# Will this change to a Trainium2 kernel pass its check?

The kernel runs 3 model parts in a row (gemma1b, dsv2, olmo1) on the 8 cores of one Trainium2 chip. It is written with Tile and Bass and kept as a source tree under src/, which a build step joins into one file. The check builds it, runs it in the instruction-level simulator with the race detector on, and compares the outputs with a reference. The source before the change passes.

## The change

~~~diff
--- a/src/common/setup.py
+++ b/src/common/setup.py
@@ -1,7 +1,7 @@
 import numpy as np
 from concourse import bass, mybir
 from src.common.arena import BF16, F32, WEIGHT, half
-from src.common.consts import ALU, EPS, FAR, GAINS, LATER, ROWS
+from src.common.consts import ALU, FAR, GAINS, LATER, LOG_EXP, ROWS
 from src.common import tables
 I32 = mybir.dt.int32
 AT = WEIGHT + 138496
@@ -24,6 +24,7 @@
     return t
 def load_first(nc, ins, c, t):
     nc.scalar.dma_start(c.ident32[:], t.tables[:, 0:128])
+    nc.scalar.preload_act_table_set(LOG_EXP)
     for name, (first, rows, _, _) in GAINS.items():
         if first < LATER:
             nc.scalar.dma_start(t.grow[first : first + rows, :], ins[name].rearrange("(r d) -> r d", d=128))
@@ -55,14 +56,9 @@
             dve.up(nc.vector.tensor_scalar(c.gain[:, at : at + count], got[:, at - first : at - first + count], added, factor, ALU.add, ALU.mult))
 def fill_first(nc, lanes, arena, c, t):
     b = arena.banks
-    uses = [c.eps, c.ident, c.ones, c.ident32, c.gain, c.cos1, c.sin1, c.cosq, c.sinq, t.grow, t.own, t.query, b[0], b[2]]
+    uses = [c.ident, c.gain, c.cos1, c.sin1, c.cosq, c.sinq, t.grow, t.own, t.query, b[0], b[2]]
     with lanes.section("setup", uses) as s:
         pe, act, dve = s.pe, s.act, s.dve
-        nc.vector.memset(c.ones[:], 1.0)
-        for i, value in enumerate(EPS):
-            nc.vector.memset(c.eps[:, i : i + 1], value)
-        ident = dve.up(nc.vector.tensor_copy(c.ident[:], c.ident32[:]))
-        nc.tensor.wait_ge(dve.sem, ident)
         rows = pe.up(nc.tensor.transpose(half(b[0])[:, 0:LATER], t.grow[:LATER, :], c.ident[:LATER, :LATER]))
         for i in range(2):
             last = nc.tensor.transpose(half(b[2])[:, 64 * i : 64 * i + 48], t.own[:48, i, :], c.ident[:48, :48])
--- a/src/common/softmax.py
+++ b/src/common/softmax.py
@@ -1,15 +1,20 @@
 from src.common.consts import ACT, ALU
 LOW = -3.0e38
-def rows(nc, s, bank, mask, masked, p, normed, st, ready, scale=1.0):
+def exps(nc, s, groups, scale=1.0):
     act, dve = s.act, s.dve
-    nc.vector.wait_ge(s.pe.sem, ready)
-    top = dve.up(nc.vector.tensor_tensor_reduce(masked, bank, mask, 1.0, LOW, ALU.add, ALU.max, st[:, 0:1]))
-    nc.vector.wait_ge(dve.sem, top)
-    top = dve.up(nc.vector.tensor_scalar(st[:, 1:2], st[:, 0:1], -scale, None, ALU.mult))
-    nc.scalar.wait_ge(dve.sem, top)
-    got = act.up(nc.scalar.activation(p, masked, ACT.Exp, bias=st[:, 1:2], scale=scale, accum_out=st[:, 2:3]))
-    nc.vector.wait_ge(act.sem, got)
-    inv = dve.up(nc.vector.reciprocal(st[:, 3:4], st[:, 2:3]))
-    nc.vector.wait_ge(dve.sem, inv)
-    return dve.up(nc.vector.tensor_scalar(normed, p, st[:, 3:4], None, ALU.mult))
+    tops = []
+    for bank, mask, masked, _, st, ready in groups:
+        nc.vector.wait_ge(s.pe.sem, ready)
+        top = dve.up(nc.vector.tensor_tensor_reduce(masked, bank, mask, 1.0, LOW, ALU.add, ALU.max, st[:, 0:1]))
+        nc.vector.wait_ge(dve.sem, top)
+        tops.append(dve.up(nc.vector.tensor_scalar(st[:, 1:2], st[:, 0:1], -scale, None, ALU.mult)))
+    counts = []
+    for (_, _, masked, p, st, _), top in zip(groups, tops):
+        nc.scalar.wait_ge(dve.sem, top)
+        counts.append(act.up(nc.scalar.activation(p, masked, ACT.Exp, bias=st[:, 1:2], scale=scale)))
+    return counts
+def sums(nc, ones, bank, weights, tiles):
+    for k in range(tiles):
+        last = nc.tensor.matmul(bank, ones[:, :], weights(k), start=k == 0, stop=k == tiles - 1)
+    return last
 
--- a/src/dsv2/mix.py
+++ b/src/dsv2/mix.py
@@ -1,16 +1,24 @@
-from src.common import ffn
+from src.common import ffn, softmax
+from src.common.consts import ALU
 from src.dsv2.config import TILES
 def run(env, m):
-    nc, lanes, c, b = env.nc, env.lanes, env.c, env.banks
-    with lanes.section("dsv2.mix", [m.v, m.pt, m.mix, m.wo, m.part, *b[:6]]) as s:
+    nc, c, b = env.nc, env.c, env.banks
+    with env.lanes.section("dsv2.mix", [m.v, m.pt, m.inv, m.mix, m.wo, m.part, c.ones, *b[:7]]) as s:
         pe, dve = s.pe, s.dve
-        ready = []
+        for h in range(2):
+            total = softmax.sums(nc, c.ones, b[6][:, 256 * h : 256 * h + 256], lambda k: m.pt[:, h, k, :], 2)
+        total = pe.up(total)
         for h in range(2):
             for k in range(2):
                 last = nc.tensor.matmul(b[h][:, :256], m.v[:, k, 128 * h : 128 * h + 128], m.pt[:, h, k, :], start=k == 0, stop=k == 1)
-            full = pe.up(last)
-            nc.vector.wait_ge(pe.sem, full)
-            ready.append(dve.up(nc.vector.tensor_copy(m.mix[:, h, :], b[h][:, :256])))
+            pe.up(last)
+        nc.vector.wait_ge(pe.sem, total)
+        inv = dve.up(nc.vector.reciprocal(m.inv[:].rearrange("p h q -> p (h q)"), b[6][:, :]))
+        nc.vector.wait_ge(dve.sem, inv)
+        ready = []
+        for h in range(2):
+            nc.vector.wait_ge(pe.sem, total + 1 + h)
+            ready.append(dve.up(nc.vector.tensor_tensor(m.mix[:, h, :], b[h][:, :256], m.inv[:, h, :], ALU.mult)))
         ffn.lower(
             nc, s, b[2:6], range(TILES), 2,
             lambda n, k: m.wo[:, k, 128 * n : 128 * n + 128],
--- a/src/dsv2/plan.py
+++ b/src/dsv2/plan.py
@@ -28,8 +28,8 @@
     "t": (A + 47008, [128, 2, 256], F32),
     "sm": (W + 146688, [128, 4, 256], F32),
     "st": (A + 53888, [128, 16], F32),
-    "p": (W + 138496, [128, 4, 256], F32),
-    "pn": (W + 142592, [128, 4, 256], BF16),
+    "p": (W + 138496, [128, 4, 256], BF16),
+    "inv": (W + 140544, [128, 2, 256], F32),
     "pt": (W + 144640, [128, 2, 2, 256], BF16),
     "part": (A + 37088, [128, 8, 16, 32], BF16),
     "sums": (A + 22848, [128, 8, 16, 32], BF16),
--- a/src/dsv2/scores.py
+++ b/src/dsv2/scores.py
@@ -2,21 +2,22 @@
 from src.common.arena import half
 def run(env, m):
     nc, lanes, c, b = env.nc, env.lanes, env.c, env.banks
-    with lanes.section("dsv2.scores", [m.q, m.kn, m.kr, m.sm, m.p, m.pn, m.pt, m.st, c.mask2, c.ident, *b[:6]]) as s:
+    with lanes.section("dsv2.scores", [m.q, m.kn, m.kr, m.sm, m.p, m.pt, m.st, c.mask2, c.ident, *b[:6]]) as s:
         pe, act, dve = s.pe, s.act, s.dve
-        full = []
+        groups = []
         for i in range(4):
             h, q = i // 2, slice(128 * (i % 2), 128 * (i % 2) + 128)
             nc.tensor.matmul(b[i][:, :256], m.q[:, h, q], m.kn[:, h, :], start=True, stop=False)
-            full.append(pe.up(nc.tensor.matmul(b[i][:, :256], m.q[:, 2, q], m.kr[:, h, :], start=False, stop=True)))
+            full = pe.up(nc.tensor.matmul(b[i][:, :256], m.q[:, 2, q], m.kr[:, h, :], start=False, stop=True))
+            groups.append((b[i][:, :256], c.mask2[:, i % 2, :], m.sm[:, i, :], m.p[:, i, :], m.st[:, 2 * i : 2 * i + 2], full))
+        counts = softmax.exps(nc, s, groups)
         for i in range(4):
             h, at = i // 2, 128 * (i % 2)
-            done = softmax.rows(nc, s, b[i][:, :256], c.mask2[:, i % 2, :], m.sm[:, i, :], m.p[:, i, :], m.pn[:, i, :], m.st[:, 4 * i : 4 * i + 4], full[i])
-            nc.tensor.wait_ge(dve.sem, done)
+            nc.tensor.wait_ge(act.sem, counts[i])
             for k in range(2):
-                last = nc.tensor.transpose(half(b[4 + h])[:, 256 * k + at : 256 * k + at + 128], m.pn[:, i, 128 * k : 128 * k + 128], c.ident[:, :])
+                last = nc.tensor.transpose(half(b[4 + h])[:, 256 * k + at : 256 * k + at + 128], m.p[:, i, 128 * k : 128 * k + 128], c.ident[:, :])
             flipped = pe.up(last)
             if i % 2:
-                nc.scalar.wait_ge(pe.sem, flipped)
-                act.up(nc.scalar.copy(m.pt[:, h, :, :].rearrange("p k q -> p (k q)"), half(b[4 + h])[:, :512]))
+                nc.vector.wait_ge(pe.sem, flipped)
+                dve.up(nc.vector.tensor_copy(m.pt[:, h, :, :].rearrange("p k q -> p (k q)"), half(b[4 + h])[:, :512]))
 
--- a/src/gemma1b/entry.py
+++ b/src/gemma1b/entry.py
@@ -1,32 +1,43 @@
 from concourse import bass
 from src.common import norms
 from src.common.arena import half
-from src.common.consts import ALU, gain
+from src.common.consts import ALU, EPS, gain
 from src.gemma1b.config import OWN, TILES, TURN
 def load(nc, ins, m, pid):
     nc.sync.dma_start(m.xo[:OWN, :], ins["gemma1b_x"].rearrange("(j c) d -> c j d", c=8)[bass.ds(pid, 1), :, :].rearrange("o j d -> (o j) d"))
-def run(env, m):
+def root(env, m):
     nc, lanes, c, b = env.nc, env.lanes, env.c, env.banks
-    with lanes.section("gemma.entry", [m.xo, m.xt, m.sq, m.xg, m.rs, m.hmine, c.ident, c.ones, c.gain, c.eps, b[6], b[7]]) as s:
+    with lanes.section("gemma.root", [m.xo, m.xt, m.sq, m.rs, c.ident, c.ident32, c.ones, c.eps, b[6], b[7]]) as s:
         pe, act, dve = s.pe, s.act, s.dve
+        nc.vector.memset(c.ones[:], 1.0)
+        for i, value in enumerate(EPS):
+            nc.vector.memset(c.eps[:, i : i + 1], value)
+        ident = dve.up(nc.vector.tensor_copy(c.ident[:], c.ident32[:]))
+        nc.tensor.wait_ge(dve.sem, ident)
         for k in range(TILES):
             last = nc.tensor.transpose(half(b[6])[:, 48 * k : 48 * k + 48], m.xo[:OWN, 128 * k : 128 * k + 128], c.ident[:OWN, :OWN])
         own = pe.up(last)
-        nc.vector.wait_ge(pe.sem, own)
-        xt = dve.up(nc.vector.tensor_copy(m.xt[:].rearrange("p n t -> p (n t)"), half(b[6])[:, 0:432]))
-        nc.scalar.wait_ge(dve.sem, xt)
-        sq = act.up(norms.squares(nc, m.sq[:], m.xt[:]))
-        nc.vector.wait_ge(dve.sem, xt)
-        xg = dve.up(nc.vector.tensor_tensor(m.xg[:], m.xt[:], norms.over_tokens(gain(c, "gemma1b_g_a"), OWN), ALU.mult))
+        flat = lambda t: t[:].rearrange("p n t -> p (n t)")
+        nc.scalar.wait_ge(pe.sem, own)
+        sq = act.up(norms.squares(nc, flat(m.sq), half(b[6])[:, 0:432]))
+        nc.vector.wait_ge(act.sem, sq)
+        dve.up(nc.vector.tensor_copy(flat(m.xt), half(b[6])[:, 0:432]))
         nc.tensor.wait_ge(act.sem, sq)
         total = pe.up(norms.total(nc, c.ones, b[7][:, :OWN], lambda k: m.sq[:, k, :], TILES))
-        root = norms.root(nc, s, m.rs[:], b[7][:, :OWN], c.eps[:, 0:1], (pe, total))
-        nc.vector.wait_ge(act.sem, root)
+        norms.root(nc, s, m.rs[:], b[7][:, :OWN], c.eps[:, 0:1], (pe, total))
+def run(env, m):
+    nc, lanes, c = env.nc, env.lanes, env.c
+    with lanes.section("gemma.entry", [m.xt, m.xg, m.rs, m.hmine, c.gain]) as s:
+        dve = s.dve
+        xg = dve.up(nc.vector.tensor_tensor(m.xg[:], m.xt[:], norms.over_tokens(gain(c, "gemma1b_g_a"), OWN), ALU.mult))
         nc.vector.wait_ge(dve.sem, xg)
         halves = lambda ap: ap.rearrange("p n (s t) -> p s n t", s=2)
         for i in range(2):
             got = dve.up(nc.vector.tensor_tensor(m.hmine[:, i, :, :], halves(m.xg[:])[:, i, :, :], norms.over_tiles(m.rs[:, TURN * i : TURN * i + TURN], TILES), ALU.mult))
         nc.vector.wait_ge(dve.sem, got)
-        copies = m.hmine[:, 0:2, :, :].rearrange("p s n t -> p (s n t)").unsqueeze(1).to_broadcast([128, 3, 432])
-        dve.up(nc.vector.tensor_copy(m.hmine[:, 2:8, :, :].rearrange("p (r s) n t -> p r (s n t)", r=3), copies))
+        nc.scalar.wait_ge(dve.sem, got)
+        pair = lambda ap: ap.rearrange("p s n t -> p (s n t)")
+        copies = pair(m.hmine[:, 0:2, :, :]).unsqueeze(1).to_broadcast([128, 2, 432])
+        dve.up(nc.vector.tensor_copy(m.hmine[:, 2:6, :, :].rearrange("p (r s) n t -> p r (s n t)", r=2), copies))
+        s.act.up(nc.scalar.copy(pair(m.hmine[:, 6:8, :, :]), pair(m.hmine[:, 0:2, :, :])))
 
--- a/src/gemma1b/mix.py
+++ b/src/gemma1b/mix.py
@@ -1,15 +1,20 @@
-from src.common import ffn
+from src.common import ffn, softmax
+from src.common.consts import ALU
 from src.gemma1b.config import QUERIES as Q, TILES
 def run(env, m):
     nc, b = env.nc, env.banks
-    with env.lanes.section("gemma.mix", [m.v, m.pt, m.mix, m.wo, m.yhead, b[0], b[1], b[3], *b[4:8]]) as s:
+    with env.lanes.section("gemma.mix", [m.v, m.pt, m.inv, m.mix, m.wo, m.yhead, env.c.ones, *b]) as s:
         ready = []
+        total = s.pe.up(softmax.sums(nc, env.c.ones, b[2][:, :Q], lambda i: m.pt[:, i, :], 3))
+        nc.vector.wait_ge(s.pe.sem, total)
+        inv = s.dve.up(nc.vector.reciprocal(m.inv[:], b[2][:, :Q]))
         for part in range(2):
             for i in range(3):
                 last = nc.tensor.matmul(b[part][:, :Q], m.v[:, i, 128 * part : 128 * part + 128], m.pt[:, i, :], start=i == 0, stop=i == 2)
             full = s.pe.up(last)
             nc.vector.wait_ge(s.pe.sem, full)
-            ready.append(s.dve.up(nc.vector.tensor_copy(m.mix[:, part, :], b[part][:, :Q])))
+            nc.vector.wait_ge(s.dve.sem, inv)
+            ready.append(s.dve.up(nc.vector.tensor_tensor(m.mix[:, part, :], b[part][:, :Q], m.inv[:], ALU.mult)))
         ffn.lower(
             nc, s, b[3:8], range(TILES), 2,
             lambda n, k: m.wo[:, k, 128 * n : 128 * n + 128],
--- a/src/gemma1b/plan.py
+++ b/src/gemma1b/plan.py
@@ -26,8 +26,8 @@
     "qrs": (A + 19008, [128, 192], F32),
     "qt": (A + 19776, [128, 2, 192], BF16),
     "sm": (A + 20544, [128, 2, 384], F32),
-    "p": (A + 23616, [128, 2, 384], F32),
-    "pn": (A + 26688, [128, 2, 384], BF16),
+    "p": (A + 23616, [128, 2, 384], BF16),
+    "inv": (A + 25152, [128, 192], F32),
     "pt": (A + 28224, [128, 3, 192], BF16),
     "st": (A + 29376, [128, 16], F32),
     "mix": (A + 29440, [128, 2, 192], BF16),
--- a/src/gemma1b/scores.py
+++ b/src/gemma1b/scores.py
@@ -4,21 +4,15 @@
 ROWS = 2 * OWN
 def run(env, m):
     nc, lanes, c, b = env.nc, env.lanes, env.c, env.banks
-    uses = [m.qt, m.kvall, m.vt, m.v, m.sm, m.p, m.pn, m.pt, m.st, c.mask1, c.ident, *b[:5]]
+    uses = [m.qt, m.kvall, m.vt, m.v, m.sm, m.p, m.pt, m.st, c.mask1, c.ident, *b[:5]]
     with lanes.section("gemma.scores", uses) as s:
         pe, act, dve = s.pe, s.act, s.dve
         ready = []
+        packed = dve.up(nc.vector.tensor_copy(m.vt[:].rearrange("p n (c t) -> p c n t", c=8), m.kvall[:, :, 2:4, :]))
         for g in range(2):
             for part in range(2):
                 last = nc.tensor.matmul(b[g][:ROWS, :384], m.qt[:, part, ROWS * g : ROWS * g + ROWS], m.kvall[:, :, part, :], start=part == 0, stop=part == 1)
-                if g + part == 0:
-                    env.stream.tick()
             ready.append(pe.up(last))
-        packed = dve.up(nc.vector.tensor_copy(m.vt[:].rearrange("p n (c t) -> p c n t", c=8), m.kvall[:, :, 2:4, :]))
-        done = []
-        for g in range(2):
-            st = m.st[:ROWS, 4 * g : 4 * g + 4]
-            done.append(softmax.rows(nc, s, b[g][:ROWS, :384], c.mask1[:ROWS, g, :], m.sm[:ROWS, g, :], m.p[:ROWS, g, :], m.pn[:ROWS, g, :], st, ready[g]))
         nc.tensor.wait_ge(dve.sem, packed)
         for i in range(3):
             for part in range(2):
@@ -26,16 +20,13 @@
         values = pe.up(last)
         nc.scalar.wait_ge(pe.sem, values)
         act.up(nc.scalar.copy(m.v[:].rearrange("p i e -> p (i e)"), half(b[4])[:, :768]))
+        groups = [(b[g][:ROWS, :384], c.mask1[:ROWS, g, :], m.sm[:ROWS, g, :], m.p[:ROWS, g, :], m.st[:ROWS, 2 * g : 2 * g + 2], ready[g]) for g in range(2)]
+        counts = softmax.exps(nc, s, groups)
         for g in range(2):
-            nc.tensor.wait_ge(dve.sem, done[g])
+            nc.tensor.wait_ge(act.sem, counts[g])
             for i in range(3):
-                last = nc.tensor.transpose(half(b[2 + g])[:, ROWS * i : ROWS * i + ROWS], m.pn[:ROWS, g, 128 * i : 128 * i + 128], c.ident[:ROWS, :ROWS])
+                last = nc.tensor.transpose(half(b[2 + g])[:, ROWS * i : ROWS * i + ROWS], m.p[:ROWS, g, 128 * i : 128 * i + 128], c.ident[:ROWS, :ROWS])
             flipped = pe.up(last)
-            dst, src = m.pt[:, :, ROWS * g : ROWS * g + ROWS], half(b[2 + g])[:, 0 : 3 * ROWS].rearrange("p (i q) -> p i q", i=3)
-            if g:
-                nc.vector.wait_ge(pe.sem, flipped)
-                dve.up(nc.vector.tensor_copy(dst, src))
-            else:
-                nc.scalar.wait_ge(pe.sem, flipped)
-                act.up(nc.scalar.copy(dst, src))
+            nc.vector.wait_ge(pe.sem, flipped)
+            dve.up(nc.vector.tensor_copy(m.pt[:, :, ROWS * g : ROWS * g + ROWS], half(b[2 + g])[:, 0 : 3 * ROWS].rearrange("p (i q) -> p i q", i=3)))
 
--- a/src/olmo1/config.py
+++ b/src/olmo1/config.py
@@ -3,6 +3,7 @@
 PAIRS = HEADS * SEQS
 SCALE = 0.088388348
 def cached(pair):
-    h, seq = divmod(pair, SEQS)
-    return seq * HEADS + h
+    h, col = divmod(pair, SEQS)
+    core, token = divmod(col, OWN)
+    return (8 * token + core) * HEADS + h
 
--- a/src/olmo1/mix.py
+++ b/src/olmo1/mix.py
@@ -1,14 +1,21 @@
 from src.common.consts import ALU
 from src.olmo1.config import PAIRS, cached
 def run(env, m):
-    nc, lanes, c, b = env.nc, env.lanes, env.c, env.banks
-    with lanes.section("olmo.mix", [m.v, m.pt, m.vt, m.t, m.mix, b[4], b[5]]) as s:
+    nc, b = env.nc, env.banks
+    with env.lanes.section("olmo.mix", [m.v, m.pt, m.vt, m.t, m.inv, m.mix, b[4], b[5]]) as s:
         pe, dve = s.pe, s.dve
         for pair in range(PAIRS):
             last = nc.tensor.matmul(b[5][:, pair : pair + 1], m.v[:, cached(pair), :], m.pt[:, pair : pair + 1], start=True, stop=True)
         full = pe.up(last)
-        t = dve.up(nc.vector.tensor_tensor(m.t[:], m.vt[:], b[4][:, :PAIRS], ALU.mult))
+        new, past = b[4][:, :PAIRS], b[4][:, 128 : 128 + PAIRS]
+        t = dve.up(nc.vector.tensor_copy(m.inv[:], new))
         nc.vector.wait_ge(dve.sem, t)
+        t = dve.up(nc.vector.tensor_tensor(m.inv[:], m.inv[:], past, ALU.add))
+        dve.up(nc.vector.tensor_tensor(m.t[:], m.vt[:], new, ALU.mult))
+        nc.vector.wait_ge(dve.sem, t)
+        inv = dve.up(nc.vector.reciprocal(m.inv[:], m.inv[:]))
         nc.vector.wait_ge(pe.sem, full)
-        dve.up(nc.vector.tensor_tensor(m.mix[:].rearrange("p h t -> p (h t)"), b[5][:, :PAIRS], m.t[:], ALU.add))
+        t = dve.up(nc.vector.tensor_tensor(m.t[:], m.t[:], b[5][:, :PAIRS], ALU.add))
+        nc.vector.wait_ge(dve.sem, t)
+        dve.up(nc.vector.tensor_tensor(m.mix[:].rearrange("p h t -> p (h t)"), m.t[:], m.inv[:], ALU.mult))
 
--- a/src/olmo1/output.py
+++ b/src/olmo1/output.py
@@ -4,7 +4,7 @@
 def residual(env, m):
     nc, c, b = env.nc, env.c, env.banks
     with env.lanes.section("olmo.residual", [m.res, m.resp, m.x, c.ident, b[4]]) as s:
-        packed = s.dve.up(nc.vector.tensor_copy(m.resp[:].rearrange("p n (t r) -> p r n t", r=8), m.res[:]))
+        packed = s.dve.up(nc.vector.tensor_copy(m.resp[:].rearrange("p n (r t) -> p r n t", r=8), m.res[:]))
         nc.tensor.wait_ge(s.dve.sem, packed)
         for n in range(2):
             last = nc.tensor.transpose(half(b[4])[:SEQS, 128 * n : 128 * n + 128], m.resp[:, n, :], c.ident[:, :])
@@ -23,5 +23,7 @@
 def buffer(env):
     return env.nc.dram_tensor("y2_all", [8, SEQS, 256], BF16)
 def store(env, every, out):
-    env.nc.sync.dma_start(out.rearrange("b (r n) -> r b n", r=8), every[:, :, :])
+    rows = every.rearrange("r (c j) n -> r c j n", c=8)
+    for r in range(8):
+        env.nc.sync.dma_start(out.rearrange("(j c) (r n) -> r c j n", c=8, r=8)[r], rows[r])
 
--- a/src/olmo1/plan.py
+++ b/src/olmo1/plan.py
@@ -21,8 +21,8 @@
     "prod": (A + 16736, [128, 96], F32),
     "s": (A + 17120, [128, 96], F32),
     "st": (A + 17504, [128, 16], F32),
-    "p": (A + 17568, [128, 128], F32),
-    "pn": (A + 18080, [128, 128], BF16),
+    "p": (A + 17568, [128, 128], BF16),
+    "inv": (A + 17824, [128, 96], F32),
     "pt": (A + 18336, [128, 96], BF16),
     "new": (A + 18528, [128, 128], F32),
     "t": (A + 19040, [128, 96], F32),
--- a/src/olmo1/scores.py
+++ b/src/olmo1/scores.py
@@ -1,42 +1,37 @@
+from concourse import mybir
+from src.common.arena import half
 from src.common.consts import ACT, ALU
-from src.common.arena import half
 from src.olmo1.config import PAIRS, SCALE, cached
-from concourse import mybir
-def run(env, m):
-    nc, lanes, c, b = env.nc, env.lanes, env.c, env.banks
-    uses = [m.k, m.qr, m.s, m.st, m.p, m.pn, m.pt, m.new, c.ident, c.ident32, b[0], b[1], b[2], b[3], b[4]]
-    with lanes.section("olmo.scores", uses) as s:
-        pe, act, dve = s.pe, s.act, s.dve
+def products(env, m):
+    nc, c, b = env.nc, env.c, env.banks
+    with env.lanes.section("olmo.products", [m.k, m.qr, m.s, c.ident32, b[0], b[1]]) as s:
         for pair in range(PAIRS):
             last = nc.tensor.matmul(b[0][:, pair : pair + 1], m.k[:, cached(pair), :], m.qr[:, pair : pair + 1], start=True, stop=True)
-        full = pe.up(last)
-        nc.vector.wait_ge(pe.sem, full)
-        copied = dve.up(nc.vector.tensor_copy(m.s[:], b[0][:, :PAIRS]))
-        nc.tensor.wait_ge(dve.sem, copied)
-        rows = pe.up(nc.tensor.transpose(b[1][:PAIRS, :128], m.s[:, :], c.ident32[:, :]))
+        full = s.pe.up(last)
+        nc.vector.wait_ge(s.pe.sem, full)
+        copied = s.dve.up(nc.vector.tensor_copy(m.s[:], b[0][:, :PAIRS]))
+        nc.tensor.wait_ge(s.dve.sem, copied)
+        s.pe.up(nc.tensor.transpose(b[1][:PAIRS, :128], m.s[:, :], c.ident32[:, :]))
+def weights(env, m):
+    nc, b = env.nc, env.banks
+    with env.lanes.section("olmo.weights", [m.st, m.p, m.new, b[1], b[3]]) as s:
+        act, dve = s.act, s.dve
         st = lambda i: m.st[:PAIRS, i : i + 1]
-        nc.vector.wait_ge(pe.sem, rows)
         a = dve.up(nc.vector.reduce_max(st(0), b[1][:PAIRS, :128], axis=mybir.AxisListType.X))
         nc.vector.wait_ge(dve.sem, a)
         a = dve.up(nc.vector.tensor_tensor(st(1), st(0), b[3][:PAIRS, 0:1], ALU.max))
         nc.vector.wait_ge(dve.sem, a)
         a = dve.up(nc.vector.tensor_scalar(st(2), st(1), -SCALE, None, ALU.mult))
         nc.scalar.wait_ge(dve.sem, a)
-        act.up(nc.scalar.activation(m.p[:PAIRS, :], b[1][:PAIRS, :128], ACT.Exp, bias=st(2), scale=SCALE, accum_out=st(3)))
-        e = act.up(nc.scalar.activation(st(4), b[3][:PAIRS, 0:1], ACT.Exp, bias=st(2), scale=SCALE))
-        nc.vector.wait_ge(act.sem, e)
-        a = dve.up(nc.vector.tensor_tensor(st(5), st(3), st(4), ALU.add))
-        nc.vector.wait_ge(dve.sem, a)
-        a = dve.up(nc.vector.reciprocal(st(6), st(5)))
-        nc.vector.wait_ge(dve.sem, a)
-        a = dve.up(nc.vector.tensor_scalar(m.pn[:PAIRS, :], m.p[:PAIRS, :], st(6), None, ALU.mult))
-        nc.tensor.wait_ge(dve.sem, a)
-        flipped = pe.up(nc.tensor.transpose(half(b[2])[:, :PAIRS], m.pn[:PAIRS, :], c.ident[:PAIRS, :PAIRS]))
-        nc.scalar.wait_ge(pe.sem, flipped)
-        act.up(nc.scalar.copy(m.pt[:], half(b[2])[:, :PAIRS]))
-        a = dve.up(nc.vector.tensor_tensor(st(7), st(4), st(6), ALU.mult))
-        nc.vector.wait_ge(dve.sem, a)
-        a = dve.up(nc.vector.tensor_copy(m.new[:PAIRS, :], st(7).to_broadcast([PAIRS, 128])))
-        nc.tensor.wait_ge(dve.sem, a)
-        pe.up(nc.tensor.matmul(b[4][:, :PAIRS], m.new[:PAIRS, :], c.ident32[:PAIRS, :PAIRS], start=True, stop=True))
+        act.up(nc.scalar.activation(m.p[:PAIRS, :], b[1][:PAIRS, :128], ACT.Exp, bias=st(2), scale=SCALE))
+        act.up(nc.scalar.activation(m.new[:PAIRS, :], b[3][:PAIRS, 0:1].to_broadcast([PAIRS, 128]), ACT.Exp, bias=st(2), scale=SCALE))
+def flip(env, m):
+    nc, c, b = env.nc, env.c, env.banks
+    with env.lanes.section("olmo.flip", [m.p, m.pt, m.new, c.ident, c.ident32, c.ones, b[2], b[4]]) as s:
+        flipped = s.pe.up(nc.tensor.transpose(half(b[2])[:, :PAIRS], m.p[:PAIRS, :], c.ident[:PAIRS, :PAIRS]))
+        nc.vector.wait_ge(s.pe.sem, flipped)
+        copied = s.dve.up(nc.vector.tensor_copy(m.pt[:], half(b[2])[:, :PAIRS]))
+        nc.tensor.matmul(b[4][:, :PAIRS], m.new[:PAIRS, :], c.ident32[:PAIRS, :PAIRS], start=True, stop=True)
+        nc.tensor.wait_ge(s.dve.sem, copied)
+        s.pe.up(nc.tensor.matmul(b[4][:, 128 : 128 + PAIRS], c.ones[:, :], m.pt[:, :], start=True, stop=True))
 
--- a/src/olmo1/token.py
+++ b/src/olmo1/token.py
@@ -10,7 +10,7 @@
             for h in range(HEADS):
                 at = PAIRS * (i % 2) + SEQS * h
                 for k in range(TILES):
-                    last = nc.tensor.matmul(bank[:, at : at + SEQS], w[:, k, 128 * h : 128 * h + 128], m.hall[:, :, k, :].rearrange("p c t -> p t c"), start=k == 0, stop=k == TILES - 1)
+                    last = nc.tensor.matmul(bank[:, at : at + SEQS], w[:, k, 128 * h : 128 * h + 128], m.hall[:, :, k, :], start=k == 0, stop=k == TILES - 1)
             if i:
                 full = pe.up(last)
             if i == 1:
--- a/src/schedule.py
+++ b/src/schedule.py
@@ -43,7 +43,7 @@
     with tc.manual_schedule():
         gemma_attention(env, g, d, t)
         gemma_ffn(env, g, d)
-        dsv2_attention(env, d, g)
+        dsv2_attention(env, d, g, o)
         dsv2_out(env, d, g, o)
         d_ffn.first(env, d)
         env.stream.gate()
@@ -57,9 +57,10 @@
     pid = nc.sync.partition_id()
     g_entry.load(nc, env.ins, g, pid)
     setup.load_own(nc, env.ins, env.c, t, pid)
-    stream.run(g_layer.attention_loads(env, g))
-    nc.scalar.preload_act_table_set(LOG_EXP)
+    *first, wo = g_layer.attention_loads(env, g)
+    stream.run(first)
     with Round(tc, [g.hq[:], g.kvall[:], g.ysums[:], g.hall[:]]) as r:
+        g_entry.root(env, g)
         setup.fill_first(nc, env.lanes, env.arena, env.c, t)
         g_entry.run(env, g)
         r.scatter(0, g.hmine[:])
@@ -69,6 +70,7 @@
         setup.mask(nc, env.lanes, env.c, t)
         g_queries.run(env, g)
         stream.gate()
+        stream.batch(*wo)
         stream.run(g_layer.lift_loads(env, g))
         g_scores.run(env, g)
         g_mix.run(env, g)
@@ -88,32 +90,34 @@
     stream.batch(*more["w_kv"])
     stream.batch(*more["w_q"])
     d_ffn.prepare(env, d)
-    stream.batch(d_layer.lift_loads(env, d)[0])
+    stream.batch(*d_layer.lift_loads(env, d)[:2])
     g_ffn.lower(env, g)
-def dsv2_attention(env, d, g):
+def dsv2_attention(env, d, g, o):
     nc, tc, stream = env.nc, env.tc, env.stream
     more = d_layer.lift_loads(env, d)
     with Round(tc, [g.sumsa[:], d.hall[:], d.latall[:]]) as r:
         r.scatter(0, g.parta[:])
         d_layer.pack(env, d)
         nc.scalar.preload_act_table_set(GELU)
-        g_ffn.lift_piece(env, g, 0, 6)
+        g_ffn.lift_piece(env, g, 0, 3)
         nc.scalar.preload_act_table_set(LOG_EXP)
         g_fold.run(env, g, second=False)
         stream.gate()
-        stream.batch(*more[1:3])
+        stream.batch(*more[2:4])
         d_entry.run(env, d)
         r.gather(1, d.h[:])
         d_latent.run(env, d)
         r.gather(2, d.lat[:])
         nc.scalar.preload_act_table_set(GELU)
-        g_ffn.lift_piece(env, g, 6, 7)
+        g_ffn.lift_piece(env, g, 3, 7)
         nc.scalar.preload_act_table_set(LOG_EXP)
         d_queries.run(env, d)
         stream.gate()
-        stream.batch(*more[3:])
+        stream.batch(*more[4:])
         d_ffn.prepare_lower(env, d)
         stream.batch(*d_layer.lower_loads(env, d))
+        stream.batch(*o_layer.loads(env, o)["k0"])
+        stream.batch(*o_layer.loads(env, o)["k1"])
         d_keys.run(env, d)
     d_scores.run(env, d)
     d_mix.run(env, d)
@@ -122,11 +126,12 @@
         r.scatter(0, d.part[:])
         g_ffn.lower_piece(env, g, 0, 9)
         r.scatter(2, g.partb[:])
+        o_cache.run(env, o, 0, 16)
         d_attn_out.run(env, d)
         env.stream.gate()
-        env.stream.batch(*o_layer.loads(env, o)["k0"])
+        env.stream.batch(*o_layer.loads(env, o)["qkv"][:1])
         r.gather(1, d.h[:])
-        o_cache.run(env, o, 0, 24)
+        o_cache.run(env, o, 16, 56)
         g_fold.run(env, g, second=True)
 def tail(env, g, d, o, outs, more):
     nc, tc, stream = env.nc, env.tc, env.stream
@@ -138,7 +143,6 @@
         nc.scalar.preload_act_table_set(LOG_EXP)
         d_fold.run(env, d, second=False)
         stream.gate()
-        stream.batch(*more["qkv"][1:])
         stream.batch(*more["v"])
         stream.batch(*more["wo"])
         o_entry.run(env, o, d.y1t)
@@ -151,11 +155,13 @@
         d_ffn.lift_piece(env, d, 2, 6)
         nc.scalar.preload_act_table_set(LOG_EXP)
         o_token.run(env, o)
-        o_cache.run(env, o, 24, 96)
+        o_cache.run(env, o, 56, 96)
         o_output.residual(env, o)
         d_ffn.lower_piece(env, d, 0, 16)
         r.scatter(3, d.partb[:])
-        o_scores.run(env, o)
+        o_scores.products(env, o)
+        o_scores.weights(env, o)
+        o_scores.flip(env, o)
         o_mix.run(env, o)
         r.gather(2, o.mix[:])
         d_fold.run(env, d, second=True)
~~~

## Review

This look lists the files below src/ so that the places holding memory plans, streams and schedule order can be found. Which files exist there?

~~~text
$ wc -l src/*
    1 src/NAME
  206 src/build.py
   22 src/common/arena.py
   38 src/common/consts.py
   11 src/common/env.py
   39 src/common/exchange.py
   46 src/common/ffn.py
   32 src/common/heads.py
   17 src/common/leave.py
   17 src/common/norms.py
   37 src/common/order.py
  115 src/common/setup.py
   14 src/common/softmax.py
   28 src/common/stream.py
   19 src/common/tables.py
   25 src/dsv2/attn_out.py
    7 src/dsv2/config.py
   18 src/dsv2/entry.py
   41 src/dsv2/ffn.py
   13 src/dsv2/fold.py
   33 src/dsv2/keys.py
   25 src/dsv2/latent.py
   18 src/dsv2/layer.py
   19 src/dsv2/mix.py
   11 src/dsv2/output.py
   47 src/dsv2/plan.py
   26 src/dsv2/queries.py
   21 src/dsv2/scores.py
   41 src/gemma1b/attn_out.py
    8 src/gemma1b/config.py
   31 src/gemma1b/entry.py
   38 src/gemma1b/ffn.py
   26 src/gemma1b/fold.py
   25 src/gemma1b/keys.py
   13 src/gemma1b/layer.py
   18 src/gemma1b/mix.py
   11 src/gemma1b/output.py
   50 src/gemma1b/plan.py
   21 src/gemma1b/queries.py
   40 src/gemma1b/scores.py
   17 src/main.py
   22 src/olmo1/cache.py
    7 src/olmo1/config.py
   24 src/olmo1/entry.py
   10 src/olmo1/layer.py
   13 src/olmo1/mix.py
   26 src/olmo1/output.py
   35 src/olmo1/plan.py
   41 src/olmo1/scores.py
   31 src/olmo1/token.py
  166 src/schedule.py
 1660 total
~~~

The listing shows src/schedule.py with 166 lines as the file that orders the stages. This look reads the schedule. In what order do the stages and weight loads stand there?

~~~text
$ cat -n src/schedule.py | sed -n '1,80p'
1	import src.dsv2.attn_out as d_attn_out
2	import src.dsv2.entry as d_entry
3	import src.dsv2.ffn as d_ffn
4	import src.dsv2.fold as d_fold
5	import src.dsv2.keys as d_keys
6	import src.dsv2.latent as d_latent
7	import src.dsv2.layer as d_layer
8	import src.dsv2.mix as d_mix
9	import src.dsv2.output as d_output
10	import src.dsv2.plan as d_plan
11	import src.dsv2.queries as d_queries
12	import src.dsv2.scores as d_scores
13	import src.gemma1b.attn_out as g_attn_out
14	import src.gemma1b.entry as g_entry
15	import src.gemma1b.ffn as g_ffn
16	import src.gemma1b.fold as g_fold
17	import src.gemma1b.keys as g_keys
18	import src.gemma1b.layer as g_layer
19	import src.gemma1b.mix as g_mix
20	import src.gemma1b.output as g_output
21	import src.gemma1b.plan as g_plan
22	import src.gemma1b.queries as g_queries
23	import src.gemma1b.scores as g_scores
24	import src.olmo1.cache as o_cache
25	import src.olmo1.entry as o_entry
26	import src.olmo1.layer as o_layer
27	import src.olmo1.mix as o_mix
28	import src.olmo1.output as o_output
29	import src.olmo1.plan as o_plan
30	import src.olmo1.scores as o_scores
31	import src.olmo1.token as o_token
32	from src.common import setup
33	from src.common.consts import GELU, LOG_EXP, SILU
34	from src.common.env import Env
35	from src.common.exchange import Round, on_rank0
36	def run(tc, ins, outs, stack):
37	    nc = tc.nc
38	    env = Env(tc, ins, stack)
39	    g = env.arena.lay("gemma", g_plan.TABLE)
40	    d = env.arena.lay("dsv2", d_plan.TABLE)
41	    o = env.arena.lay("olmo", o_plan.TABLE)
42	    t = setup.place(nc, env.arena)
43	    with tc.manual_schedule():
44	        gemma_attention(env, g, d, t)
45	        gemma_ffn(env, g, d)
46	        dsv2_attention(env, d, g)
47	        dsv2_out(env, d, g, o)
48	        d_ffn.first(env, d)
49	        env.stream.gate()
50	        more = o_layer.loads(env, o)
51	        env.stream.batch(*more["k1"])
52	        env.stream.batch(*more["qkv"])
53	        tail(env, g, d, o, outs, more)
54	def gemma_attention(env, g, d, t):
55	    nc, tc, stream = env.nc, env.tc, env.stream
56	    setup.load_first(nc, env.ins, env.c, t)
57	    pid = nc.sync.partition_id()
58	    g_entry.load(nc, env.ins, g, pid)
59	    setup.load_own(nc, env.ins, env.c, t, pid)
60	    stream.run(g_layer.attention_loads(env, g))
61	    nc.scalar.preload_act_table_set(LOG_EXP)
62	    with Round(tc, [g.hq[:], g.kvall[:], g.ysums[:], g.hall[:]]) as r:
63	        setup.fill_first(nc, env.lanes, env.arena, env.c, t)
64	        g_entry.run(env, g)
65	        r.scatter(0, g.hmine[:])
66	        g_keys.run(env, g)
67	        r.gather(1, g.kvo[:])
68	        setup.load_rest(nc, env.ins, env.c, t)
69	        setup.mask(nc, env.lanes, env.c, t)
70	        g_queries.run(env, g)
71	        stream.gate()
72	        stream.run(g_layer.lift_loads(env, g))
73	        g_scores.run(env, g)
74	        g_mix.run(env, g)
75	        r.scatter(2, g.yhead[:])
76	        g_attn_out.run(env, g)
77	        stream.gate()
78	        more = d_layer.attention_loads(env, d)
79	        stream.batch(*more["w_o"], *more["w_lift"])
80	        r.gather(3, g.h2[:])
~~~

The listing gave src/schedule.py 166 lines, so its second half needs a separate look. Which loads and stages follow in dsv2_attention and tail?

~~~text
$ cat -n src/schedule.py | sed -n '81,160p'
81	        setup.fill_rest(nc, env.lanes, env.arena, env.c, t)
82	def gemma_ffn(env, g, d):
83	    stream = env.stream
84	    g_ffn.lift(env, g)
85	    stream.gate()
86	    stream.run(g_layer.lower_loads(env, g))
87	    more = d_layer.attention_loads(env, d)
88	    stream.batch(*more["w_kv"])
89	    stream.batch(*more["w_q"])
90	    d_ffn.prepare(env, d)
91	    stream.batch(d_layer.lift_loads(env, d)[0])
92	    g_ffn.lower(env, g)
93	def dsv2_attention(env, d, g):
94	    nc, tc, stream = env.nc, env.tc, env.stream
95	    more = d_layer.lift_loads(env, d)
96	    with Round(tc, [g.sumsa[:], d.hall[:], d.latall[:]]) as r:
97	        r.scatter(0, g.parta[:])
98	        d_layer.pack(env, d)
99	        nc.scalar.preload_act_table_set(GELU)
100	        g_ffn.lift_piece(env, g, 0, 6)
101	        nc.scalar.preload_act_table_set(LOG_EXP)
102	        g_fold.run(env, g, second=False)
103	        stream.gate()
104	        stream.batch(*more[1:3])
105	        d_entry.run(env, d)
106	        r.gather(1, d.h[:])
107	        d_latent.run(env, d)
108	        r.gather(2, d.lat[:])
109	        nc.scalar.preload_act_table_set(GELU)
110	        g_ffn.lift_piece(env, g, 6, 7)
111	        nc.scalar.preload_act_table_set(LOG_EXP)
112	        d_queries.run(env, d)
113	        stream.gate()
114	        stream.batch(*more[3:])
115	        d_ffn.prepare_lower(env, d)
116	        stream.batch(*d_layer.lower_loads(env, d))
117	        d_keys.run(env, d)
118	    d_scores.run(env, d)
119	    d_mix.run(env, d)
120	def dsv2_out(env, d, g, o):
121	    with Round(env.tc, [d.sums[:], d.hall2[:], g.sumsb[:]]) as r:
122	        r.scatter(0, d.part[:])
123	        g_ffn.lower_piece(env, g, 0, 9)
124	        r.scatter(2, g.partb[:])
125	        d_attn_out.run(env, d)
126	        env.stream.gate()
127	        env.stream.batch(*o_layer.loads(env, o)["k0"])
128	        r.gather(1, d.h[:])
129	        o_cache.run(env, o, 0, 24)
130	        g_fold.run(env, g, second=True)
131	def tail(env, g, d, o, outs, more):
132	    nc, tc, stream = env.nc, env.tc, env.stream
133	    y0, y1, y2 = g_output.buffer(env), d_output.buffer(env), o_output.buffer(env)
134	    with Round(tc, [d.sumsa[:], o.hall[:], o.mixall[:], d.sumsb[:], o.res[:], y0[:], y1[:], y2[:]]) as r:
135	        r.scatter(0, d.parta[:])
136	        nc.scalar.preload_act_table_set(SILU)
137	        d_ffn.lift_piece(env, d, 0, 2)
138	        nc.scalar.preload_act_table_set(LOG_EXP)
139	        d_fold.run(env, d, second=False)
140	        stream.gate()
141	        stream.batch(*more["qkv"][1:])
142	        stream.batch(*more["v"])
143	        stream.batch(*more["wo"])
144	        o_entry.run(env, o, d.y1t)
145	        r.gather(1, o.h[:])
146	        r.scatter(4, d.y1t[:, :, 0:6].rearrange("p (s n) t -> p s n t", s=8))
147	        g_output.rows(env, g)
148	        r.to_rank0(5, g.nat[:48, :])
149	        on_rank0(tc, lambda: g_output.store(env, y0, outs[0]))
150	        nc.scalar.preload_act_table_set(SILU)
151	        d_ffn.lift_piece(env, d, 2, 6)
152	        nc.scalar.preload_act_table_set(LOG_EXP)
153	        o_token.run(env, o)
154	        o_cache.run(env, o, 24, 96)
155	        o_output.residual(env, o)
156	        d_ffn.lower_piece(env, d, 0, 16)
157	        r.scatter(3, d.partb[:])
158	        o_scores.run(env, o)
159	        o_mix.run(env, o)
160	        r.gather(2, o.mix[:])
~~~

Lines 49 to 52 of src/schedule.py, which no hunk touches, still batch k1 and qkv before the tail, while the change adds k0 and k1 batches inside dsv2_attention. What does a batch or a gate do in stream.py?

~~~text
$ cat -n src/common/stream.py | sed -n '1,28p'
1	class Stream:
2	    DEPTH = 8
3	    def __init__(self, tc):
4	        self.tc, self.turn = tc, 0
5	        self.sems = [tc.alloc_semaphore(f"stream{i}") for i in range(self.DEPTH)]
6	        self.pace, self.ticks, self.need = tc.alloc_semaphore("pace"), 0, 0
7	    def tick(self):
8	        self.tc.nc.tensor.nop().then_inc(self.pace, 1)
9	        self.ticks += 1
10	    def gate(self):
11	        self.need = self.ticks
12	    def batch(self, *loads):
13	        sem = self.sems[self.turn % self.DEPTH]
14	        tensors = list({id(load[0]): load[0] for load in loads}.values())
15	        with self.tc.tile_critical(name=f"load{self.turn}", done={(sem, 16 * len(loads)): [t[:] for t in tensors]}):
16	            if self.need:
17	                self.tc.nc.sync.wait_ge(self.pace, self.need)
18	                self.need = 0
19	            for tensor, source, *dst in loads:
20	                self.tc.nc.sync.dma_start(dst[0] if dst else tensor[:], source).then_inc(sem, 16)
21	        self.turn += 1
22	    def run(self, batches):
23	        for loads in batches:
24	            self.batch(*loads)
25	def pieces(tensor, source, cuts, dst=None):
26	    dst = tensor[:] if dst is None else dst
27	    edges = [0, *cuts, source.shape[1]]
28	    return [(tensor, source[:, a:z, :], dst[:, a:z, :]) for a, z in zip(edges, edges[1:])]
~~~

The schedule's second half shows k0 batched at line 127 and qkv[1:] batched at line 141. This look opens the olmo load lists. Which tiles do k0, k1, qkv, v and wo write?

~~~text
$ cat -n src/olmo1/layer.py | sed -n '1,10p'
1	def loads(env, m):
2	    rows = lambda name: env.ins["olmo1_" + name].rearrange("(k p) n -> p k n", p=128)
3	    cache = lambda name: env.ins["olmo1_" + name].rearrange("b h s e -> s (b h) e")
4	    k, wo = cache("k_past"), rows("w_o")
5	    return {
6	        "k0": [(m.k, k[:, :48, :], m.k[:, :48, :])], "k1": [(m.k, k[:, 48:, :], m.k[:, 48:, :])],
7	        "qkv": [(m.wq, rows("w_q")), (m.wk, rows("w_k")), (m.wv, rows("w_v"))],
8	        "v": [(m.v, cache("v_past"))],
9	        "wo": [(m.wo0, wo[:, 0:8, :]), (m.wo1, wo[:, 8:16, :])],
10	    }
~~~

The schedule calls o_cache.run with pair ranges that the change splits anew as 0 to 16, 16 to 56 and 56 to 96. Which rows of the cache does each range read or rewrite?

~~~text
$ cat -n src/olmo1/cache.py | sed -n '1,22p'
1	from src.common.arena import half
2	from src.olmo1.config import PAIRS
3	def run(env, m, first=0, last=PAIRS, banks=(6, 7)):
4	    nc, lanes, c, b = env.nc, env.lanes, env.c, [env.banks[i] for i in banks]
5	    with lanes.section("olmo.cache", [m.k, c.ident, *b]) as s:
6	        pe, act, dve = s.pe, s.act, s.dve
7	        freed = []
8	        for g, at in enumerate(range(first, last, 8)):
9	            bank = half(b[g % len(b)])
10	            if g >= len(b):
11	                line, count = freed[g - len(b)]
12	                nc.tensor.wait_ge(line.sem, count)
13	            for i in range(8):
14	                end = nc.tensor.transpose(bank[:, 128 * i : 128 * i + 128], m.k[:, at + i, :], c.ident[:, :])
15	            full = pe.up(end)
16	            dst = m.k[:, at : at + 8, :].rearrange("p n e -> p (n e)")
17	            if g % 2:
18	                nc.vector.wait_ge(pe.sem, full)
19	                freed.append((dve, dve.up(nc.vector.tensor_copy(dst, bank))))
20	            else:
21	                nc.scalar.wait_ge(pe.sem, full)
22	                freed.append((act, act.up(nc.scalar.copy(dst, bank))))
~~~

The change takes p from float32 to BF16 in the olmo plan, removes pn and adds inv at A + 17824. This look opens the plan before the change. Where do all olmo tiles lie?

~~~text
$ cat -n src/olmo1/plan.py | sed -n '1,35p'
1	from src.common.arena import BF16, F32, WEIGHT as W, WORK as A
2	TABLE = {
3	    "k": (W + 71232, [128, 96, 128], BF16),
4	    "v": (W + 46656, [128, 96, 128], BF16),
5	    "wq": (W + 95808, [128, 16, 256], BF16),
6	    "wk": (W + 104000, [128, 16, 256], BF16),
7	    "wv": (W + 138496, [128, 16, 256], BF16),
8	    "wo0": (W + 112192, [128, 8, 256], BF16),
9	    "wo1": (W + 146688, [128, 8, 256], BF16),
10	    "mean": (A + 11520, [128, 6], F32),
11	    "cen": (A + 11552, [128, 16, 6], F32),
12	    "cg": (A + 11936, [128, 16, 6], F32),
13	    "sq": (A + 12320, [128, 16, 6], BF16),
14	    "rs": (A + 12512, [128, 8], F32),
15	    "h": (A + 12544, [128, 16, 6], BF16),
16	    "hall": (A + 13280, [128, 8, 16, 6], BF16),
17	    "qk": (A + 14816, [128, 192], BF16),
18	    "turned": (A + 15200, [128, 192], F32),
19	    "qr": (A + 15968, [128, 192], BF16),
20	    "vt": (A + 16352, [128, 96], F32),
21	    "prod": (A + 16736, [128, 96], F32),
22	    "s": (A + 17120, [128, 96], F32),
23	    "st": (A + 17504, [128, 16], F32),
24	    "p": (A + 17568, [128, 128], F32),
25	    "pn": (A + 18080, [128, 128], BF16),
26	    "pt": (A + 18336, [128, 96], BF16),
27	    "new": (A + 18528, [128, 128], F32),
28	    "t": (A + 19040, [128, 96], F32),
29	    "mix": (A + 19424, [128, 2, 48], BF16),
30	    "mixall": (A + 52256, [128, 8, 2, 48], BF16),
31	    "res": (A + 30400, [128, 8, 2, 6], BF16),
32	    "resp": (A + 30592, [128, 2, 48], BF16),
33	    "x": (A + 30784, [128, 256], BF16),
34	    "y": (A + 31296, [128, 256], BF16),
35	}
~~~

The olmo plan closes byte overlap for the new inv tile: 17568 + 256 = 17824 and 17824 + 384 = 18208, below pt at 18336. Hazards named: olmo.mix adds into m.t after its product without a wait for it; k1 is loaded a second time after pairs 48 to 55 were rewritten in place. Does one engine order its own accesses?

~~~text
$ grep -rnE 'same[- ]engine|same engine|pipelin|in[- ]order|race detector' docs
(library or docs, not printed)
~~~

The search pointed to docs/trainium-docs/engines/02-vector-engine.md lines 313 to 354, which deal with drain, same-engine reads after writes and held instructions. This look reads that span. Does the read of m.t in olmo.mix count as ordered after its product?

~~~text
$ cat -n docs/trainium-docs/engines/02-vector-engine.md | sed -n '311,366p'
(library or docs, not printed)
~~~

Page 02-vector-engine.md line 325 leaves the semaphore of a same-engine data dependency to the author in raw Bass. It reports stale reads measured on trn2 in the default relaxed ordering mode, between consecutive vector operations without a semaphore; a semaphore, one vector operation between or strict ordering removed each. olmo.mix has a reciprocal between product and addition. This look searches the docs. What pairs on one engine does the detector report?

~~~text
$ grep -rnE 'race detector|intervening|RaceDetector|relaxed ordering' docs
(library or docs, not printed)
~~~

The docs search pointed to docs/trainium-docs/engines/04-gpsimd-engine.md line 145, where the detector's report concerns a Pool instruction that reads, without a wait, partitions which another Q7 core wrote in the Pool instruction before it. This look reads lines 132 to 148. Which unwaited pairs on one engine does that page say are reported?

~~~text
$ cat -n docs/trainium-docs/engines/04-gpsimd-engine.md | sed -n '132,148p'
(library or docs, not printed)
~~~

The rule for the pair in olmo.mix on the vector engine is still to be shown for the detector. This look opens the shared rotary routine, src/common/heads.py, whose length of 32 lines in the listing suggests several vector results at once. Does a passing sequence read a result while the wait in front of it covers an earlier count than that result's?

~~~text
$ cat -n src/common/heads.py | sed -n '1,32p'
1	from src.common.consts import ACT, ALU
2	from src.common.norms import root
3	def squares(nc, s, sq, lo, hi, ready):
4	    counts = []
5	    for i, bank in enumerate((lo, hi)):
6	        nc.scalar.wait_ge(s.pe.sem, ready[i])
7	        counts.append(s.act.up(nc.scalar.activation(sq[:, i, :], bank, ACT.Square)))
8	    return counts
9	def totals(nc, s, ones, bank, sq, counts):
10	    for i in range(2):
11	        nc.tensor.wait_ge(s.act.sem, counts[i])
12	        last = nc.tensor.matmul(bank, ones[:, :], sq[:, i, :], start=i == 0, stop=i == 1)
13	    return s.pe.up(last)
14	def turn(nc, s, lo, hi, gains, cos, sin, prod, counts):
15	    dve = s.dve
16	    nc.vector.wait_ge(s.act.sem, counts[0])
17	    dve.up(nc.vector.scalar_tensor_tensor(prod(0), lo, gains[:, 0:1], cos, ALU.mult, ALU.mult))
18	    dve.up(nc.vector.scalar_tensor_tensor(prod(1), lo, gains[:, 0:1], sin, ALU.mult, ALU.mult))
19	    nc.vector.wait_ge(s.act.sem, counts[1])
20	    first = dve.up(nc.vector.scalar_tensor_tensor(prod(2), hi, gains[:, 1:2], sin, ALU.mult, ALU.mult))
21	    second = dve.up(nc.vector.scalar_tensor_tensor(prod(3), hi, gains[:, 1:2], cos, ALU.mult, ALU.mult))
22	    nc.vector.wait_ge(dve.sem, first)
23	    dve.up(nc.vector.tensor_tensor(prod(0), prod(0), prod(2), ALU.subtract))
24	    nc.vector.wait_ge(dve.sem, second)
25	    return dve.up(nc.vector.tensor_tensor(prod(1), prod(1), prod(3), ALU.add))
26	def finish(nc, s, out, prod, rs, bank, total_count, last, eps):
27	    dve = s.dve
28	    nc.vector.wait_ge(s.act.sem, root(nc, s, rs, bank, eps, (s.pe, total_count)))
29	    nc.vector.wait_ge(dve.sem, last)
30	    for i in range(2):
31	        count = dve.up(nc.vector.tensor_tensor(out[:, i, :], prod(i), rs, ALU.mult))
32	    return count
~~~

heads.py lines 20 to 25 wait for a vector result even with another operation between. Two hazards stay open: m.t in the changed olmo.mix, and k rows 48 to 55 loaded again. Which failure does the check report first?

## Verdict

1. The change normalises after the value products, moves the constant fills into gemma.root, loads olmo k earlier and reorders olmo columns.
2. Memory: olmo p ends at 17568 + 256 = 17824 and inv at 17824 + 384 = 18208, below pt at 18336. Closed.
3. gemma.root: the tensor engine waits for ident, copied after the memsets. Closed likely.
4. olmo.mix before: product into m.t, wait for its count, then addition. Now the vector counts are 1 copy, 2 inv addition, 3 product into m.t, 4 reciprocal, 5 addition reading m.t. Before 5 the last wait on the vector count is for 2, and the wait after it is for the tensor engine's count, so nothing before 5 waits for 3. 02-vector-engine.md line 325 leaves the semaphore of a same-engine data dependency to the author in raw Bass, though one operation between also removed the stale reads measured there on trn2 in the default relaxed ordering mode; heads.py lines 20 to 25 wait even with an operation between. The report at 04-gpsimd-engine.md line 145 concerns Pool instructions and does not settle this pair. Open, likely reported.
5. k1 is loaded in dsv2_attention, cache 16 to 56 rewrites rows 48 to 55, then unchanged schedule line 51 loads rows 48 to 95 again, and the tail starts at 56. Those rows stay untransposed: wrong values if the run finishes.
6. The detector likely stops the run before the comparison, so the race weighs most.

Forecast: data race.

## The check

~~~text
tile_stack_gemma1b_dsv2_olmo1.py: 49 modules, 1532 lines
E   concourse.bass_interp.WorkerRaceCondition: Worker process crashed during simulation: 1 (exit code 1), 2 (exit code 1), 3 (exit code 1), 4 (exit code 1), 5 (exit code 1), 6 (exit code 1), 7 (exit code 1), 8 (exit code 1)
E   Worker 1 raised bass_rust.RaceCondition: Single-core race (core 0)
E   READ(timed_kernel/olmo_t_228) without proper synchronization with prior op WRITE(timed_kernel/olmo_t_228) which is DVE instruction #197, but this READ is only synchronized with DVE instructions through #196.
E   Prior Instruction I-3348 : DVE TensorTensor out=[dt.float32@timed_kernel/olmo_t_228_set:[[96, 128], [1, 96]]] in=[dt.float32@timed_kernel/olmo_vt_220_set:[[96, 128], [1, 96]], dt.float32@bank4_set:[[512, 128], [1, 96]]] op=AluOpType.mult  update:S[lane_dve0]++1 layer=timed_kernel
E   Current Instruction I-3352 : DVE TensorTensor wait:S[lane_pe0]>=39 out=[dt.float32@timed_kernel/olmo_t_228_set:[[96, 128], [1, 96]]] in=[dt.float32@timed_kernel/olmo_t_228_set:[[96, 128], [1, 96]], dt.float32@bank5_set:[[512, 128], [1, 96]]] op=AluOpType.add  update:S[lane_dve0]++1 layer=timed_kernel
E   Prior WRITE AP: PhysicalAccessPattern(ap=[[96, 128], [1, 96]], offset=0, dtype=dt.float32, dynamic_ap_info=None, memref='timed_kernel/olmo_t_228', memsetref='timed_kernel/olmo_t_228_set', shape_register=None, bass_ap=None)
E   Current READ AP: PhysicalAccessPattern(ap=[[96, 128], [1, 96]], offset=0, dtype=dt.float32, dynamic_ap_info=None, memref='timed_kernel/olmo_t_228', memsetref='timed_kernel/olmo_t_228_set', shape_register=None, bass_ap=None)
E   Shadow view of prior WRITE:2274
E   Shadow view of current READ:2274
E   Prior Instruction Traceback:
E     File "test_sim_stack_gemma1b_dsv2_olmo1.py", line 1161, in test_tile_stack_gemma1b_dsv2_olmo1
E       _rtest()
E     File "test_sim_stack_gemma1b_dsv2_olmo1.py", line 867, in test_tile_stack_gemma1b_dsv2_olmo1
E       _ret = tile_stack_gemma1b_dsv2_olmo1_kernel(tc, ins, outs)
E     File "src/main.py:17, in tile_stack_gemma1b_dsv2_olmo1_kernel
E       schedule__run(tc, {name: ap for name, ap in ins.items()}, outs, stack)
E     File "src/schedule.py:53, in schedule__run
E       schedule__tail(env, g, d, o, outs, more)
E     File "src/schedule.py:165, in schedule__tail
E       olmo1_mix__run(env, o)
E     File "src/olmo1/mix.py:14, in olmo1_mix__run
E       dve.up(nc.vector.tensor_tensor(m.t[:], m.vt[:], new, common_consts__ALU.mult))
E   Current Instruction Traceback:
E     File "test_sim_stack_gemma1b_dsv2_olmo1.py", line 1161, in test_tile_stack_gemma1b_dsv2_olmo1
E       _rtest()
E     File "test_sim_stack_gemma1b_dsv2_olmo1.py", line 867, in test_tile_stack_gemma1b_dsv2_olmo1
E       _ret = tile_stack_gemma1b_dsv2_olmo1_kernel(tc, ins, outs)
E     File "src/main.py:17, in tile_stack_gemma1b_dsv2_olmo1_kernel
E       schedule__run(tc, {name: ap for name, ap in ins.items()}, outs, stack)
E     File "src/schedule.py:53, in schedule__run
E       schedule__tail(env, g, d, o, outs, more)
E     File "src/schedule.py:165, in schedule__tail
E       olmo1_mix__run(env, o)
E     File "src/olmo1/mix.py:18, in olmo1_mix__run
E       t = dve.up(nc.vector.tensor_tensor(m.t[:], m.t[:], b[5][:, :olmo1_config__PAIRS], common_consts__ALU.add))
E   caused by RuntimeError: in instruction I-3352: OpDebugInfo(OpDebugInfoData { op_name: None, tensorizer_id: None, filename: Some("tile_stack_gemma1b_dsv2_olmo1.py"), lineno: Some(1073), bass_funcname: Some("olmo1_mix__run"), kernel_name: Some("test_tile_stack_gemma1b_dsv2_olmo1:timed_kernel"), 
E   (The other workers' errors are in this exception's `raised`, and on stderr.)
1 failed
~~~

## Finding the cause

The run reported the m.t read in olmo.mix line 18 against the product of line 14, DVE instruction 197 against 196. The messages do not name the second k1 load. Which batches of olmo loads and which cache ranges does src now hold?

~~~text
$ grep -rnE '"k0"|"k1"|"qkv"|o_cache\.run|o_layer\.loads' src
src/olmo1/layer.py:6:        "k0": [(m.k, k[:, :48, :], m.k[:, :48, :])], "k1": [(m.k, k[:, 48:, :], m.k[:, 48:, :])],
src/olmo1/layer.py:7:        "qkv": [(m.wq, rows("w_q")), (m.wk, rows("w_k")), (m.wv, rows("w_v"))],
src/schedule.py:50:        more = o_layer.loads(env, o)
src/schedule.py:51:        env.stream.batch(*more["k1"])
src/schedule.py:52:        env.stream.batch(*more["qkv"])
src/schedule.py:119:        stream.batch(*o_layer.loads(env, o)["k0"])
src/schedule.py:120:        stream.batch(*o_layer.loads(env, o)["k1"])
src/schedule.py:129:        o_cache.run(env, o, 0, 16)
src/schedule.py:132:        env.stream.batch(*o_layer.loads(env, o)["qkv"][:1])
src/schedule.py:134:        o_cache.run(env, o, 16, 56)
src/schedule.py:158:        o_cache.run(env, o, 56, 96)
~~~

The traceback points to src/olmo1/mix.py lines 14 and 18. This look reads the changed mix file as it now stands. Which waits stand between the product into m.t and the addition that reads it?

~~~text
$ cat -n src/olmo1/mix.py | sed -n '1,21p'
1	from src.common.consts import ALU
2	from src.olmo1.config import PAIRS, cached
3	def run(env, m):
4	    nc, b = env.nc, env.banks
5	    with env.lanes.section("olmo.mix", [m.v, m.pt, m.vt, m.t, m.inv, m.mix, b[4], b[5]]) as s:
6	        pe, dve = s.pe, s.dve
7	        for pair in range(PAIRS):
8	            last = nc.tensor.matmul(b[5][:, pair : pair + 1], m.v[:, cached(pair), :], m.pt[:, pair : pair + 1], start=True, stop=True)
9	        full = pe.up(last)
10	        new, past = b[4][:, :PAIRS], b[4][:, 128 : 128 + PAIRS]
11	        t = dve.up(nc.vector.tensor_copy(m.inv[:], new))
12	        nc.vector.wait_ge(dve.sem, t)
13	        t = dve.up(nc.vector.tensor_tensor(m.inv[:], m.inv[:], past, ALU.add))
14	        dve.up(nc.vector.tensor_tensor(m.t[:], m.vt[:], new, ALU.mult))
15	        nc.vector.wait_ge(dve.sem, t)
16	        inv = dve.up(nc.vector.reciprocal(m.inv[:], m.inv[:]))
17	        nc.vector.wait_ge(pe.sem, full)
18	        t = dve.up(nc.vector.tensor_tensor(m.t[:], m.t[:], b[5][:, :PAIRS], ALU.add))
19	        nc.vector.wait_ge(dve.sem, t)
20	        dve.up(nc.vector.tensor_tensor(m.mix[:].rearrange("p h t -> p (h t)"), m.t[:], m.inv[:], ALU.mult))
~~~

Lines 12, 15 and 19 of mix.py wait on dve.sem and line 17 on pe.sem, and no wait covers the product of line 14 before line 18. Schedule line 51 reloads rows 48 to 95 after line 134 rewrote 48 to 55. Which tolerance and which other errors does the log print?

~~~text
$ grep -rnE 'tol|allclose|mismatch|assert_|resid|without proper' check.log
511:E   READ(timed_kernel/olmo_t_228) without proper synchronization with prior op WRITE(timed_kernel/olmo_t_228) which is DVE instruction #197, but this READ is only synchronized with DVE instructions through #196.
~~~

Rows of m.k are read as transposed keys in olmo.products. This look searches the uses of m.k and o.k below src/olmo1. Does any stage other than the cache pass turn rows 48 to 55 again?

~~~text
$ grep -rnE 'm\.k[^a-z_]|o\.k[^a-z_]' src/olmo1
src/olmo1/layer.py:6:        "k0": [(m.k, k[:, :48, :], m.k[:, :48, :])], "k1": [(m.k, k[:, 48:, :], m.k[:, 48:, :])],
src/olmo1/cache.py:5:    with lanes.section("olmo.cache", [m.k, c.ident, *b]) as s:
src/olmo1/cache.py:14:                end = nc.tensor.transpose(bank[:, 128 * i : 128 * i + 128], m.k[:, at + i, :], c.ident[:, :])
src/olmo1/cache.py:16:            dst = m.k[:, at : at + 8, :].rearrange("p n e -> p (n e)")
src/olmo1/scores.py:7:    with env.lanes.section("olmo.products", [m.k, m.qr, m.s, c.ident32, b[0], b[1]]) as s:
src/olmo1/scores.py:9:            last = nc.tensor.matmul(b[0][:, pair : pair + 1], m.k[:, cached(pair), :], m.qr[:, pair : pair + 1], start=True, stop=True)
~~~

The log holds the m.t message and no tolerance line, and among the m.k uses the in-place transpose of cache.py lines 14 to 16 stands alone. Rows 48 to 55 are thus loaded raw again by schedule line 51 and not turned. Does the kernel pass with a wait for the reciprocal and without that second load?

The message names the read of olmo_t in mix.py line 18 (I-3352) against the write of line 14 (I-3348), vector instruction 197, while waits reach 196. In the section the vector counts are 1 copy, 2 inv addition, 3 product into m.t, 4 reciprocal; line 15 waits for 2, line 17 for the tensor engine, so nothing before line 18 waits for 3. The change kept the count inv without waiting for it before line 18. Waiting for 4 covers 3 and the reciprocal. Separately, a defect not in the message: the change loads k1 at schedule line 120 and turns pairs 16 to 55 at line 134, yet line 51 loads rows 48 to 95 again, leaving rows 48 to 55 untransposed for olmo.products. The second load goes.

~~~diff
--- a/src/olmo1/mix.py
+++ b/src/olmo1/mix.py
@@ -15,6 +15,7 @@
         nc.vector.wait_ge(dve.sem, t)
         inv = dve.up(nc.vector.reciprocal(m.inv[:], m.inv[:]))
         nc.vector.wait_ge(pe.sem, full)
+        nc.vector.wait_ge(dve.sem, inv)
         t = dve.up(nc.vector.tensor_tensor(m.t[:], m.t[:], b[5][:, :PAIRS], ALU.add))
         nc.vector.wait_ge(dve.sem, t)
         dve.up(nc.vector.tensor_tensor(m.mix[:].rearrange("p h t -> p (h t)"), m.t[:], m.inv[:], ALU.mult))
--- a/src/schedule.py
+++ b/src/schedule.py
@@ -48,7 +48,6 @@
         d_ffn.first(env, d)
         env.stream.gate()
         more = o_layer.loads(env, o)
-        env.stream.batch(*more["k1"])
         env.stream.batch(*more["qkv"])
         tail(env, g, d, o, outs, more)
 def gemma_attention(env, g, d, t):
~~~

The race on olmo_t should disappear, because the addition then waits for vector count 4 of its section. With rows 48 to 55 of the key cache left transposed, the outputs likely agree with the reference, and the check likely passes.

~~~text
tile_stack_gemma1b_dsv2_olmo1.py: 49 modules, 1532 lines
Relative error of output 0 in the simulator: 4.996e-03
Relative error of output 1 in the simulator: 6.588e-03
Relative error of output 2 in the simulator: 7.414e-03
1 passed
~~~

The fix was run again with one part left out at a time (lines of the changed kernel):
- src/olmo1/mix.py:18: needed; without it: E   concourse.bass_interp.WorkerRaceCondition: Worker process crashed during simulation: 1 (exit code 1), 2 (exit code 1), 3 (exit code 1), 4 (exit code 1), 5 (exit code 1), 6 (exit code 1), 7 (exit c
- src/schedule.py:51: needed; without it: E   AssertionError: relative error 9.140070e-02 > 2e-2 in output 2

## Why

In src/olmo1/mix.py of the changed kernel, line 14 writes the product into m.t and line 18 reads it. Between them, line 15 waits on dve.sem for the inv addition, one count before the product, and line 17 waits on pe.sem. The run reported RaceCondition: write 197, synchronized through 196. Without the added wait for inv, WorkerRaceCondition returned.

A second fault stood behind it: schedule.py line 51 loads k1 again after o_cache turned pairs 16 to 55, leaving rows 48 to 55 untransposed. With that load left in, output 2 showed relative error 9.14e-2 against 2e-2; with both parts of the fix the check passed.

In these versions of olmo.mix, the addition reading m.t held behind a dve.sem wait for the product's count or a later one, and failed behind a wait for an earlier count.

Read before the verdict: src/schedule.py:1-80, src/schedule.py:81-160, src/common/stream.py:1-28, src/olmo1/layer.py:1-10, src/olmo1/cache.py:1-22, src/olmo1/plan.py:1-35, docs/trainium-docs/engines/02-vector-engine.md:311-366, docs/trainium-docs/engines/04-gpsimd-engine.md:132-148, src/common/heads.py:1-32.
